# Will this change to a Trainium2 kernel pass its check?

The kernel runs 3 model parts in a row (qformer, siglip, santa) on the 8 cores of one Trainium2 chip. It is written with Tile and Bass and kept as a source tree under src/, which a build step joins into one file. The check builds it, runs it in the instruction-level simulator with the race detector on, and compares the outputs with a reference. The source before the change passes.

## The change

~~~diff
--- a/src/santa/layer.py
+++ b/src/santa/layer.py
@@ -9,8 +9,7 @@
         keys.turn(k, s, p, (3, 4, 5, 6))
 def new_tokens(k, p):
     with Section(k, "t_key") as s:
-        projections.new_key(k, s, p)
-        projections.new_value(k, s, p)
+        projections.new_token(k, s, p)
     k.stream.load(k.v_rows, (k.v_rows[:, :], p.v_new[:]), reads=[p.v_new])
     row = k.v_rows[:, :].unsqueeze(0)
     k.stream.load(p.v_nat, (p.v_nat[80:81, :, 3, :], row), reads=[k.v_rows])
--- a/src/santa/plan.py
+++ b/src/santa/plan.py
@@ -16,7 +16,7 @@
         self.res_give, self.res_got = p("t_res_give", [128, 16 * 12], BF), p("t_res_got", [128, 8, 24], BF)
         self.h = Gathered(p, "t_h", CUTS, 12)
         self.q_give, self.q_got = p("t_q_give", [128, 8, 24], BF), p("t_q_got", [128, 16, 24], BF)
-        self.b_k, self.b_q = Carried(p, "c_t_k", 1), Carried(p, "c_t_q", 2)
+        self.b_q, self.h_own = Carried(p, "c_t_q", 2), p("t_h_own", [128, 16, 12], BF)
         self.v_new = p("t_v_new", [12, 128], BF)
         self.pT = p("t_pT", [81, 4, 192], BF)
         self.diag = p("t_diag", [128, 3, 64], BF)
--- a/src/santa/projections.py
+++ b/src/santa/projections.py
@@ -3,23 +3,18 @@
 from src.santa.keys import view
 ALU = mybir.AluOpType
 ACT = mybir.ActivationFunctionType
-def new_key(k, s, p):
+def new_token(k, s, p):
     nc, pe = k.nc, s.pe
-    p.b_q.make(k, s, lambda j, i: p.w_q[j // 8][:, j % 8, 128 * i : 128 * i + 128], 16, "t_b_a", [(0, 2, 128, "t_b_q", 0)], 4)
-    s.dve.wait(p.b_k.make(k, s, lambda j, i: p.w_k[:, j, :], 16, "t_b_a", [(0, 1, 128, "t_b_k", 0)], 6))
     ps = k.arena.bank(2)[:, 0:12]
-    a = pe.did(chain(nc, ps, [(p.w_k[:, j, :], p.h.own(j)) for j in range(16)]))
+    a = pe.did(chain(nc, ps, [(p.w_k[:, j, :], p.h_own[:, j, :]) for j in range(16)]))
     s.dve.wait(a)
-    s.dve.did(nc.vector.tensor_scalar(view(p)[:, :, 320], ps, p.b_k.col(0), None, ALU.add))
-def new_value(k, s, p):
-    nc, pe = k.nc, s.pe
+    s.dve.did(nc.vector.tensor_scalar(view(p)[:, :, 320], ps, k.col("t_b_k"), None, ALU.add))
     ps = k.arena.bank(3)[0:12, 0:128]
-    chain(nc, ps, [(p.h.own(j), p.w_v[:, j, :]) for j in range(16)], stop=False)
-    bias = lambda j: k.col16("t_b_a", j).broadcast_to([128, 12])
-    chain(nc, ps, [(bias(j), p.w_v[:, j, :]) for j in range(16)], start=False, stop=False)
+    chain(nc, ps, [(p.h_own[:, j, :], p.w_v[:, j, :]) for j in range(16)], stop=False)
     a = pe.did(nc.tensor.matmul(ps, lhsT=k.consts.ones[0:1, 0:12], rhs=p.rows[:, 0:128], start=False, stop=True))
     s.act.wait(a)
     s.act.did(nc.scalar.copy(p.v_new[:], ps))
+    p.b_q.make(k, s, lambda j, i: p.w_q[j // 8][:, j % 8, 128 * i : 128 * i + 128], 16, "t_b_a", [(0, 2, 128, "t_b_q", 0)], 4)
 def queries(k, s, p):
     nc = k.nc
     marks = []
--- a/src/santa/residual.py
+++ b/src/santa/residual.py
@@ -10,6 +10,11 @@
         s.hand(give, s.dve.did(nc.vector.tensor_tensor(give[:], scaled, rstd, ALU.mult)))
     fill = [lambda s: tokens(12, 32)]
     layer_norm(k, s, y1T[:, :, 0:12], [first], 9, 7, 12, 1e-5, lambda lo, hi: wide("t_g_a", 12, lo, hi), 1, CUTS, emit, fill)
+    out = k.norm.out[:, 0:192].rearrange("p (j t) -> p j t", t=12)
+    rstd = k.norm.rstd[:, 0:12].unsqueeze(1).broadcast_to([128, 16, 12])
+    s.dve.did(nc.vector.tensor_tensor(out, out, rstd, ALU.mult))
+    s.dve.settle()
+    s.dve.did(nc.vector.tensor_tensor(p.h_own[:], out, wide("t_b_a", 12), ALU.add))
     s.pool.wait(first)
     give = p.res_give[:].rearrange("p (s b i) -> p i s b", b=12, i=2)
     for i, to, src in ((0, slice(0, 5), slice(0, 9, 2)), (0, slice(5, 8), slice(1, 6, 2)), (1, slice(0, 4), slice(1, 8, 2)), (1, slice(4, 8), slice(0, 7, 2))):
--- a/src/schedule.py
+++ b/src/schedule.py
@@ -100,22 +100,23 @@
         santa_load.loads(k, t, st, ("w_v",))
         siglip.out(k, s)
         st.after(s.x[1].all[1])
-        for name, tensor in (("k_past", t.k_nat), ("v_past", t.v_nat)):
-            santa_load.cache(k, name, tensor, st)
+        santa_load.cache(k, "k_past", t.k_nat, st)
         santa_load.loads(k, t, st, ("w_k",))
+        for i in range(2):
+            santa_load.half(k, st, "w_q", t.w_q, i)
         siglip.ffn(k, s)
         santa.turn_keys(k, t)
+        k.x.gather_rows("y0", k.y0_all[:, :], p.y0[:], behind=s.y.got[1])
         st.after(s.y.got[1])
-        for i in range(2):
-            santa_load.half(k, st, "w_q", t.w_q, i)
+        santa_load.half(k, st, "w_o", t.w_o, 0)
         last(k, s, t)
+        st.after(t.h.all[1])
+        santa_load.cache(k, "v_past", t.v_nat, st)
         santa.new_tokens(k, t)
         santa.queries_half(k, t)
         natural(k, "y1_rows", s.y1T, s.y1, 9, (6, 7))
-        k.x.gather_rows("y0", k.y0_all[:, :], p.y0[:], behind=t.q_got)
         st.after(t.q_got)
-        for i in range(2):
-            santa_load.half(k, st, "w_o", t.w_o, i)
+        santa_load.half(k, st, "w_o", t.w_o, 1)
         santa.attention_half(k, t)
         k.x.gather_rows("y1", k.y1_all[:, :], s.y1[:], behind=t.mix_all)
         store(k, k.outs[0], k.y0_all)
~~~

## Review

The diff moves w_q and v_past loads, splits w_o, moves the y0 gather, and replaces c_t_k with h_own. The hunk at line 100 of src/schedule.py comes first. Which order surrounds these loads, gathers and stages before the change?

~~~text
$ cat -n src/schedule.py | sed -n '60,135p'
60	    k = State(tc, ins, outs)
61	    m, st = k.memory, k.stream
62	    p, s, t = QformerPlan(m), SiglipPlan(m), SantaPlan(m)
63	    with tc.manual_schedule():
64	        halves = [*p.x, p.y, *s.x, s.y, t.h]
65	        names = ["k", "v", "mix0", "mix1", "y0", "s_mix", "y1", "t_res", "t_q", "t_mix", "t_y", *[n for h in halves for n in h.names()]]
66	        k.x = Exchanges(k, names, [*p.shared(), *s.shared(), *t.shared(), k.y0_all, k.y1_all])
67	        setup(k, p)
68	        qformer_load.first(k, p, st)
69	        qformer.self_half(k, p)
70	        st.after(p.mix_got[0])
71	        qformer_load.cross(k, p, st)
72	        qformer_load.later_vectors(k, k.stack3)
73	        more_vectors(k, "vectors3", k.nc.sync, k.stack3)
74	        qformer.first_out(k, p)
75	        extra = [*siglip_load.vectors(k, k.stack4), *santa_load.vectors(k, t, k.stack4)]
76	        more_vectors(k, "vectors4", k.nc.sync, k.stack4, extra)
77	        siglip_load.out_rest(k, st)
78	        qformer.cross_queries(k, p)
79	        st.after(p.v)
80	        qformer_load.late(k, p, st)
81	        qformer_load.ffn_weights(k, p, st)
82	        qformer.cross_half(k, p)
83	        st.after(p.mix_got[1])
84	        siglip_load.loads(k, s, st)
85	        qformer.second_out(k, p)
86	        st.after(p.x[1].all[1])
87	        siglip_load.rest_weights(k, s, st)
88	        qformer.ffn(k, p)
89	        pack(k, s)
90	        st.after(p.y.got[1])
91	        siglip_load.out_weights(k, s, st, slice(0, 4))
92	        between(k, p, s)
93	        st.after(s.x[0].all[1])
94	        siglip_load.out_weights(k, s, st, slice(4, 8))
95	        siglip_load.up_weights(k, s, st)
96	        siglip.attention(k, s)
97	        natural(k, "y0_rows", p.y0T, p.y0, 6, (3,))
98	        st.after(s.mix_got)
99	        siglip_load.down_weights(k, s, st)
100	        santa_load.loads(k, t, st, ("w_v",))
101	        siglip.out(k, s)
102	        st.after(s.x[1].all[1])
103	        for name, tensor in (("k_past", t.k_nat), ("v_past", t.v_nat)):
104	            santa_load.cache(k, name, tensor, st)
105	        santa_load.loads(k, t, st, ("w_k",))
106	        siglip.ffn(k, s)
107	        santa.turn_keys(k, t)
108	        st.after(s.y.got[1])
109	        for i in range(2):
110	            santa_load.half(k, st, "w_q", t.w_q, i)
111	        last(k, s, t)
112	        santa.new_tokens(k, t)
113	        santa.queries_half(k, t)
114	        natural(k, "y1_rows", s.y1T, s.y1, 9, (6, 7))
115	        k.x.gather_rows("y0", k.y0_all[:, :], p.y0[:], behind=t.q_got)
116	        st.after(t.q_got)
117	        for i in range(2):
118	            santa_load.half(k, st, "w_o", t.w_o, i)
119	        santa.attention_half(k, t)
120	        k.x.gather_rows("y1", k.y1_all[:, :], s.y1[:], behind=t.mix_all)
121	        store(k, k.outs[0], k.y0_all)
122	        store(k, k.outs[1], k.y1_all)
123	        santa.out_half(k, t)
124	        santa.store(k, t, outs[2])
125	        k.x.close()
~~~

The lines show that k_past and v_past followed s.x[1].all[1], w_q followed s.y.got[1], and w_o and the y0 gather followed t.q_got. The new tile t_h_own and the removed c_t_k come from the plan hunk. Where does src/santa/plan.py place t_h_own, v_past, w_o and their neighbours?

~~~text
$ cat -n src/santa/plan.py | sed -n '1,60p'
1	from src.common.arena import BF, F32
2	from src.common.carry import Carried
3	from src.common.halves import Gathered
4	CUTS = (0, 8, 16)
5	class Plan:
6	    def __init__(self, m):
7	        p = m.early.again().put
8	        self.w_k, self.w_v = p("t_w_k", [128, 16, 128], BF), p("t_w_v", [128, 16, 128], BF)
9	        self.w_q, self.w_o = ([p(f"t_{n}{i}", [128, 8, 256], BF) for i in range(2)] for n in ("w_q", "w_o"))
10	        p = m.kept.put
11	        self.rows = p("t_rows", [1, 128 + 256], BF)
12	        p = m.outs.again().put
13	        self.k_nat, self.v_nat = p("t_k_nat", [80, 12, 4, 128], BF), p("t_v_nat", [81, 12, 4, 128], BF)
14	        p = m.last.put
15	        self.kT = p("t_kT", [128, 12 * 321 + 48], BF)
16	        self.res_give, self.res_got = p("t_res_give", [128, 16 * 12], BF), p("t_res_got", [128, 8, 24], BF)
17	        self.h = Gathered(p, "t_h", CUTS, 12)
18	        self.q_give, self.q_got = p("t_q_give", [128, 8, 24], BF), p("t_q_got", [128, 16, 24], BF)
19	        self.b_k, self.b_q = Carried(p, "c_t_k", 1), Carried(p, "c_t_q", 2)
20	        self.v_new = p("t_v_new", [12, 128], BF)
21	        self.pT = p("t_pT", [81, 4, 192], BF)
22	        self.diag = p("t_diag", [128, 3, 64], BF)
23	        self.mix_give, self.mix_all = p("t_mix_give", [128, 192], BF), p("t_mix_all", [128, 8, 192], BF)
24	        self.y, self.y_all = p("t_y", [96, 256], BF), p("t_y_all", [96, 8, 256], BF)
25	    def shared(self):
26	        return [self.res_got, *self.h.all, self.q_got, self.mix_all, self.y_all]
~~~

The plan puts w_k, w_v, w_q and w_o in m.early.again(), k_nat and v_nat in m.outs.again(), and the Carried tiles in m.last. Where are the regions early, outs and last defined, and which plans put tiles in them?

~~~text
$ grep -rnE '\.(early|outs|last|kept|late|mid)\b|again\(|class (Arena|Region|Memory|Carried|Gathered|Stream|State|Exchanges|Norm)|def (again|put|bank)\b' src
src/schedule.py:24:class Memory:
src/schedule.py:26:        self.kept = a.region("kept", 25 * 1024)
src/schedule.py:27:        self.early = a.region("early", 42752)
src/schedule.py:28:        self.outs = a.region("outs", 24576)
src/schedule.py:32:        self.last = self.work.again(36 * 1024)
src/schedule.py:33:class State:
src/schedule.py:35:        self.tc, self.nc, self.ins, self.outs = tc, tc.nc, ins, outs
src/schedule.py:38:        put = m.kept.put
src/schedule.py:80:        qformer_load.late(k, p, st)
src/schedule.py:121:        store(k, k.outs[0], k.y0_all)
src/schedule.py:122:        store(k, k.outs[1], k.y1_all)
src/common/norm.py:6:class Norm:
src/common/halves.py:4:class Gathered:
src/common/arena.py:6:class Arena:
src/common/arena.py:28:    def bank(self, i, dtype=F32):
src/common/arena.py:31:class Region:
src/common/arena.py:34:    def put(self, name, shape, dtype):
src/common/arena.py:38:    def again(self, offset=0):
src/common/stream.py:7:class Stream:
src/common/exchange.py:2:class Exchanges:
src/common/carry.py:5:class Carried:
src/qformer/plan.py:11:        p = m.early.put
src/qformer/plan.py:16:        p = m.outs.put
src/qformer/plan.py:18:        p = m.kept.put
src/santa/plan.py:7:        p = m.early.again().put
src/santa/plan.py:10:        p = m.kept.put
src/santa/plan.py:12:        p = m.outs.again().put
src/santa/plan.py:14:        p = m.last.put
src/siglip/plan.py:13:        p = m.early.again(24576).put
src/siglip/plan.py:18:        p = m.kept.put
src/siglip/plan.py:21:        p = m.work.again().put
~~~

The grep shows Memory in src/schedule.py, with last as a second pass over work from offset 36 * 1024, and siglip reusing early from 24576. How large is work, what else lies beside it, and what do last() and State do?

~~~text
$ cat -n src/schedule.py | sed -n '1,60p'
1	from src.common.arena import BF, F32, Arena
2	from src.common.attend import Scratch
3	from src.common.consts import Consts
4	from src.common.exchange import Exchanges
5	from src.common.lines import Section
6	from src.common.norm import Norm
7	from src.common.rows_out import natural, store
8	from src.common.setup import more_vectors, setup
9	from src.common.stream import Stream
10	from src.common.warm import Warm
11	from src.common.vectors import Columns, Stack
12	from src.qformer import layer as qformer
13	from src.qformer import load as qformer_load
14	from src.qformer.plan import Plan as QformerPlan
15	from src.santa import layer as santa
16	from src.santa import load as santa_load
17	from src.santa import residual as santa_residual
18	from src.santa.plan import Plan as SantaPlan
19	from src.siglip import layer as siglip
20	from src.siglip import load as siglip_load
21	from src.siglip import residual as siglip_residual
22	from src.siglip.pack import pack
23	from src.siglip.plan import Plan as SiglipPlan
24	class Memory:
25	    def __init__(self, a):
26	        self.kept = a.region("kept", 25 * 1024)
27	        self.early = a.region("early", 42752)
28	        self.outs = a.region("outs", 24576)
29	        self.siglip = a.region("siglip", 29120)
30	        self.siglip_out = a.region("siglip_out", 20736)
31	        self.work = a.region("work", 62 * 1024)
32	        self.last = self.work.again(36 * 1024)
33	class State:
34	    def __init__(self, tc, ins, outs):
35	        self.tc, self.nc, self.ins, self.outs = tc, tc.nc, ins, outs
36	        self.arena = Arena(self.nc)
37	        self.memory = m = Memory(self.arena)
38	        put = m.kept.put
39	        self.sems = {n: tc.alloc_semaphore("line_" + n) for n in ("pe", "act", "dve", "pool")}
40	        self.consts, self.norm, self.attn = Consts(self, put), Norm(put), Scratch(put)
41	        self.stack, self.stack2, self.stack3, self.stack4 = (Stack(put, f"stack{i}", n) for i, n in enumerate((3, 19, 39, 100)))
42	        columns = Columns(self.stack, self.stack2, self.stack3, self.stack4)
43	        self.col, self.wide, self.cols, self.col16 = columns.col, columns.wide, columns.cols, columns.col16
44	        self.stream, self.warm = Stream(self), Warm(put, BF)
45	        self.y0_all = self.nc.dram_tensor("y0_all", [256, 768], BF)
46	        self.y1_all = self.nc.dram_tensor("y1_all", [256, 1152], BF)
47	        self.v_rows = self.nc.dram_tensor("v_rows", [12, 128], BF)
48	        self.w_rest = self.nc.dram_tensor("w_rest", [128, 1152], BF)
49	def between(k, p, s):
50	    with Section(k, "q_end") as sec:
51	        a = qformer.close(k, sec, p)
52	        siglip_residual.enter(k, sec, s, p.y0T, a)
53	    s.x[0].send(k)
54	def last(k, s, t):
55	    with Section(k, "s_end") as sec:
56	        santa_residual.enter(k, sec, t, s.y1T, siglip.close(k, sec, s))
57	    t.h.send(k)
58	    k.x.scatter("t_res", t.res_got[:], t.res_give[:].rearrange("p (s f) -> p s f", s=8))
59	def run(tc, ins, outs):
60	    k = State(tc, ins, outs)
~~~

The same grep places layer norm state in src/common/norm.py, and the residual hunk reads k.norm.out and k.norm.rstd after layer_norm has returned. What does the layer norm leave in out and rstd, on which engines, and does a bias or a partial width change these tiles before the added lines read them?

~~~text
$ cat -n src/common/norm.py | sed -n '1,75p'
1	from concourse import mybir
2	from src.common.arena import BF, F32
3	from src.common.matmul import chain
4	ALU = mybir.AluOpType
5	ACT = mybir.ActivationFunctionType
6	class Norm:
7	    def __init__(self, put):
8	        self.cen, self.out, self.sq = put("n_cen", [128, 288], F32), put("n_out", [128, 288], F32), put("n_sq", [128, 288], BF)
9	        self.near, self.rstd = put("n_near", [128, 288], BF), put("n_rstd", [128, 32], F32)
10	    def meet(self, s, bank, *more):
11	        s.dve.meet(self.near, self.cen, self.sq, self.out, self.rstd, bank, *more)
12	        s.act.meet(self.rstd, bank + 1)
13	        s.pool.meet(self.out, self.cen)
14	def total(k, ps, xb, r):
15	    def make(view):
16	        out = r[:] if view is None else view
17	        ins = k.nc.vector.tensor_tensor(out, ps, xb[:], ALU.add)
18	        return (out, ins) if view is None else ins
19	    return make
20	def layer_norm(k, s, x, ready, own, twice, width, eps, gain, bank, cuts, emit, fill=()):
21	    nc, norm, ones = k.nc, k.norm, k.consts.ones
22	    pe, act, dve, pool = s.pe, s.act, s.dve, s.pool
23	    n = own + twice
24	    view = lambda t, m: t[:, 0 : m * width].rearrange("p (j t) -> p j t", t=width)
25	    over = lambda ap, m: ap.unsqueeze(1).broadcast_to([128, m, width])
26	    cen, sq, out, rstd = view(norm.cen, own), view(norm.sq, own), view(norm.out, n), norm.rstd[:, 0:width]
27	    mean, var = (k.arena.bank(b)[:, 0:width] for b in (bank, bank + 1))
28	    fill, near = list(fill), x
29	    if callable(x):
30	        near, total = view(norm.near, own), x
31	        dve.wait(*ready)
32	        pe.wait(dve.did(total(near)))
33	        x, a = total(None)
34	        dve.wait(dve.did(a))
35	    else:
36	        pe.wait(*ready)
37	    if fill:
38	        fill.pop(0)(s)
39	    a = pe.did(chain(nc, mean, [(ones[:], near[:, j, :]) for j in [*range(own), *range(twice)]]))
40	    dve.wait(a)
41	    centered = dve.did(nc.vector.scalar_tensor_tensor(cen, over(mean, own), -1.0 / (128 * n), x, ALU.mult, ALU.add))
42	    pool.wait(centered)
43	    g = pool.did(nc.gpsimd.tensor_tensor(out[:, 0:own, :], cen, gain(0, own), ALU.mult))
44	    if twice:
45	        pool.settle()
46	        g = pool.did(nc.gpsimd.tensor_tensor(out[:, own:n, :], cen[:, 0:twice, :], gain(own, n), ALU.mult))
47	    dve.settle()
48	    a = dve.did(nc.vector.tensor_tensor(sq, cen, cen, ALU.mult))
49	    if fill:
50	        fill.pop(0)(s)
51	    pe.wait(a)
52	    a = pe.did(chain(nc, var, [(ones[:], sq[:, j, :]) for j in [*range(own), *range(twice)]]))
53	    act.wait(a)
54	    a = act.did(nc.scalar.activation(rstd, var, ACT.Ln, scale=1.0 / (128 * n), bias=k.consts.eps(eps)))
55	    act.wait(a)
56	    a = act.did(nc.scalar.activation(rstd, rstd, ACT.Exp, scale=-0.5))
57	    if fill:
58	        fill.pop(0)(s)
59	    dve.wait(a, g)
60	    for lo, hi in zip(cuts, cuts[1:]):
61	        emit(lo, hi, out[:, lo:hi, :], over(rstd, hi - lo))
~~~

Lines 59 to 61 of src/common/norm.py show DVE waiting for the Exp in rstd and the pool gain in out before emit; out keeps the product without rstd or bias, in F32, n * width wide. The residual hunk follows: which engine does emit use, and what scales and biases does it apply?

~~~text
$ cat -n src/santa/residual.py | sed -n '1,50p'
1	from concourse import mybir
2	from src.common.norm import layer_norm
3	from src.santa.plan import CUTS
4	ALU = mybir.AluOpType
5	def enter(k, s, p, y1T, tokens):
6	    nc, wide = k.nc, k.wide
7	    first = tokens(0, 12)
8	    def emit(lo, hi, scaled, rstd):
9	        give = p.h.give[p.h.part(lo)]
10	        s.hand(give, s.dve.did(nc.vector.tensor_tensor(give[:], scaled, rstd, ALU.mult)))
11	    fill = [lambda s: tokens(12, 32)]
12	    layer_norm(k, s, y1T[:, :, 0:12], [first], 9, 7, 12, 1e-5, lambda lo, hi: wide("t_g_a", 12, lo, hi), 1, CUTS, emit, fill)
13	    s.pool.wait(first)
14	    give = p.res_give[:].rearrange("p (s b i) -> p i s b", b=12, i=2)
15	    for i, to, src in ((0, slice(0, 5), slice(0, 9, 2)), (0, slice(5, 8), slice(1, 6, 2)), (1, slice(0, 4), slice(1, 8, 2)), (1, slice(4, 8), slice(0, 7, 2))):
16	        s.pool.settle()
17	        a = s.pool.did(nc.gpsimd.tensor_copy(give[:, i, to, :], y1T[:, src, 0:12]))
18	    s.hand(p.res_give, a)
~~~

The imports at line 5 of src/schedule.py place Section in src/common/lines.py, and the added lines use s.dve.did, s.dve.settle and no meet for t_h_own. What do did, wait, settle and meet do, and what does a later section's read of t_h_own wait for?

~~~text
$ cat -n src/common/lines.py | sed -n '1,75p'
1	import re
2	class Line:
3	    def __init__(self, engine, sem, psum):
4	        self.engine, self.sem, self.psum, self.n = engine, sem, psum, 0
5	    def did(self, ins):
6	        ins.then_inc(self.sem, 1)
7	        self.n += 1
8	        return self, self.n
9	    def wait(self, *marks):
10	        for line, n in marks:
11	            self.engine.wait_ge(line.sem, n)
12	    def meet(self, *tensors):
13	        tensors = [self.psum[t] if isinstance(t, int) else t for t in tensors]
14	        self.engine.clobber_nop([self.engine.lower_ap(t[:]) for t in tensors])
15	        self.engine.drain()
16	    def settle(self):
17	        if self.n:
18	            self.engine.wait_ge(self.sem, self.n)
19	class Section:
20	    def __init__(self, k, name):
21	        self.k, self.name, self.done, self.handed = k, name, {}, set()
22	        nc, psum = k.nc, k.arena.psum
23	        engines = {"pe": nc.tensor, "act": nc.scalar, "dve": nc.vector, "pool": nc.gpsimd}
24	        self.pe, self.act, self.dve, self.pool = (Line(e, k.sems[n], psum) for n, e in engines.items())
25	        self.lines = self.pe, self.act, self.dve, self.pool
26	    def hand(self, tensor, *marks):
27	        tensor = self.k.arena.psum[tensor] if isinstance(tensor, int) else tensor
28	        for line, n in marks:
29	            self.done.setdefault((line.sem, n), []).append(tensor[:])
30	        self.handed.add(tensor.name)
31	    def counted(self, sem, total, *tensors):
32	        self.done[(sem, total)] = [t[:] for t in tensors]
33	        self.handed.update(t.name for t in tensors)
34	    def __enter__(self):
35	        self.guard = self.k.tc.tile_critical(name=self.name, done=self.done)
36	        self.guard.__enter__()
37	        return self
38	    def __exit__(self, kind, value, trace):
39	        if kind is None:
40	            tensors = self.k.arena.tensors
41	            for line in self.lines:
42	                if not line.n:
43	                    continue
44	                body = " ".join(str(i) for i in self.k.nc.cur_bb.bb.instructions if str(i.engine) == str(line.engine.engine))
45	                named = dict.fromkeys(re.findall(r"sym_ap\(([^)]*)\)", body))
46	                rest = [tensors[n][:] for n in named if n in tensors and n not in self.handed]
47	                self.done.setdefault((line.sem, line.n), []).extend(rest)
48	        return self.guard.__exit__(kind, value, trace)
~~~

Residual lines 8 to 10 show emit on DVE through s.dve.did, reading out before the added in-place product with no settle between; Section lines 39 to 47 give unhanded tiles the engine's last mark. Open: t_h_own's bytes in work, this DVE overwrite, the bias vector, early loads and queue order. Which siglip tiles lie in work and early, and what does siglip meet?

~~~text
$ grep -rnE 'p\("|\bput|Gathered\(|meet\(|settle\(|def close|def ffn|Carried\(' src/siglip
src/siglip/layer.py:13:        k.attn.meet(s, ATTEND, p.mix_give, p.ext_give, p.qk, p.b_pack.cols)
src/siglip/layer.py:14:        s.act.meet(p.qk, p.v, p.b_pack.cols, 5)
src/siglip/layer.py:15:        s.pe.meet(p.w_qkv, *range(7))
src/siglip/layer.py:21:        k.norm.meet(s, 1, 0, p.r, *p.x[0].give, p.xb)
src/siglip/layer.py:22:        s.pe.meet(*p.w_o, 0, 1, 2)
src/siglip/layer.py:28:def ffn(k, p):
src/siglip/layer.py:30:        s.pe.meet(p.w_up, p.w_down, *range(7))
src/siglip/layer.py:31:        s.act.meet(p.hid, p.b_up.cols, *p.y.give, *range(6))
src/siglip/layer.py:32:        s.dve.meet(*p.y.give, 6)
src/siglip/layer.py:43:def close(k, s, p):
src/siglip/layer.py:44:    k.norm.meet(s, 1, 0, p.y1T, p.xb)
src/siglip/layer.py:45:    s.pe.meet(0, 1, 2)
src/siglip/plan.py:9:        p = m.siglip.put
src/siglip/plan.py:10:        self.w_qkv = p("s_w_qkv", [128, 9, 4, 108], BF)
src/siglip/plan.py:11:        self.w_up = p("s_w_up", [128, 9, 512], BF)
src/siglip/plan.py:12:        self.w_down = p("s_w_down", [128, 4, 1152], BF)
src/siglip/plan.py:13:        p = m.early.again(24576).put
src/siglip/plan.py:15:        self.up_rest, self.down_rest = p("s_up_rest", [128, 9, 208], BF), p("s_down_rest", [104, 2, 1152], BF)
src/siglip/plan.py:16:        p = m.siglip_out.put
src/siglip/plan.py:17:        self.w_o = [p("s_w_o0", [128, 4, 1152], BF), p("s_w_o1", [128, 5, 1152], BF)]
src/siglip/plan.py:18:        p = m.kept.put
src/siglip/plan.py:19:        self.y1T = p("s_y1T", [128, 9, 32], BF)
src/siglip/plan.py:20:        self.y1 = p("s_y1", [32, 1152], BF)
src/siglip/plan.py:21:        p = m.work.again().put
src/siglip/plan.py:22:        x0 = Gathered(p, "s_x0", CUTS, 32)
src/siglip/plan.py:23:        self.x = [x0, Gathered(p, "s_x1", CUTS, 32, x0.give)]
src/siglip/plan.py:24:        self.mix_got = p("s_mix_got", [128, 9, 32], BF)
src/siglip/plan.py:25:        self.b_pack, self.b_up, self.b_rest = Carried(p, "c_s_pack", 4), Carried(p, "c_s_up", 4), Carried(p, "c_s_rest", 2)
src/siglip/plan.py:26:        self.qk = p("s_qk", [108, 4, 256], BF)
src/siglip/plan.py:27:        self.v = p("s_v", [128, 2, 144], BF)
src/siglip/plan.py:28:        self.mix_give, self.ext_give = p("s_mix_give", [128, 8, 32], BF), p("s_ext_give", [40, 8, 32], BF)
src/siglip/plan.py:29:        self.r = p("s_r", [128, 9, 32], F32)
src/siglip/plan.py:30:        self.xb = p("s_xb", [128, 9, 32], F32)
src/siglip/plan.py:31:        self.hid, self.hid_rest = p("s_hid", [128, 4, 256], BF), p("s_hid_rest", [104, 2, 32], BF)
src/siglip/rest.py:12:        s.pe.meet(p.up_rest, p.down_rest, 4, 5, 6)
src/siglip/rest.py:13:        s.act.meet(p.hid_rest, p.b_rest.cols, 4, 5)
~~~

The siglip lines show norm.meet in close over the norm tiles, y1T and xb, and tiles in early from 24576 on; the sizes of x and y in work stay unread. Line 45 of norm.py settles before a second pool write, so how does the simulator's race detector treat two operations of one engine: does a write after a read need a semaphore wait?

~~~text
$ grep -rnE '(same.engine|in.order|pipelin|WAR\b|write.after.read|race.detect|back.to.back|overlap).*' docs
(library or docs, not printed)
~~~

The grep pointed to docs/trainium-docs/engines/02-vector-engine.md, lines 313 to 354, on same-engine order on the vector engine and on what the race detector reports. The product after emit in the residual hunk is unwaited. Do those lines require a semaphore for a write after a read on one vector queue, or for held instructions?

~~~text
$ cat -n docs/trainium-docs/engines/02-vector-engine.md | sed -n '311,358p'
(library or docs, not printed)
~~~

Lines 315 to 354 of that page speak of a same-engine read after write and of a hang; they do not settle a write after a read. The residual hunk has both kinds: out is settled before the bias, but unsettled after emit. Which same-engine pairs does the detector in lib/concourse report?

~~~text
$ grep -rnE '(WAR\b|write.after.read|same[ -]engine|same[ -]queue).*(race|order|detect|report|read|hazard|safe|wait)|(race|detector).*(WAR\b|same[ -]engine|in.order)' lib/concourse
(library or docs, not printed)
~~~

The grep in lib/concourse did not show the detector's rule; it listed notes on order and aliasing in other tools. The residual hunk's overwrite of out after emit, without a settle, still decides most. What do the docs say of write-after-read or same-engine pairs under the race detector?

~~~text
$ grep -rnE '[Ww]rite-after-read|\bWAR\b|[Rr]ace detector.*(engine|order|pair|read|write)|(unwaited|unordered) pair|[Ss]ame-engine.*(semaphore|wait|sync)' docs
(library or docs, not printed)
~~~

The docs grep did not print the detector's rule for a write after a read; it listed a line calling same-engine waits often required and one on Tile tracking such pairs. The bias width, work offsets, exchange and stream order remain open. What does the check report for the changed kernel?

## Verdict

1. The change keeps a biased copy of the norm in t_h_own, replaces c_t_k and the extra bias matmuls by it, and moves loads and the y0 gather.
2. Before, emit (residual.py:8-10) was the last DVE reader of n_out in s_end. norm.py:59 makes DVE wait for Exp and the Pool gain; lines 60-61 emit both cuts.
3. Now DVE overwrites n_out in place right after these reads. Line.did (lines.py:5-8) adds a semaphore increment and counts it, but does not wait; settle (16-18) waits, and there is none between emit and the overwrite. Section runs in tile_critical, where the kernel itself has to write the waits between the instructions of the body. The settle that was added stands only between the overwrite and the bias addition, so that read after write is closed.
4. t_h_own is not handed, so lines.py:39-47 give it DVE's last mark. This closes its later read.
5. w_q and w_o use 8192 to 24576 of early (plan.py:7-9: two tiles of 16*128*2, then four of 8*256*2); siglip reuses early from 24576. No overlap with siglip there.
6. Open: the t_b_a vector in wide, the offset of t_h_own against work, the gather and stream queue order, and b_q.make at the section's end.
7. The detector's rule for a same-engine write after read was not read. The unsettled overwrite weighs most and likely is reported as a race on n_out.

Forecast: data race.

## The check

~~~text
tile_stack_qformer_siglip_santa.py: 45 modules, 1533 lines
E   concourse.bass_interp.WorkerRaceCondition: Worker process crashed during simulation: 1 (exit code 1), 2 (exit code 1), 3 (exit code 1), 4 (exit code 1), 5 (exit code 1), 6 (exit code 1), 7 (exit code 1), 8 (exit code 1)
E   Worker 1 raised bass_rust.RaceCondition: Single-core race (core 0)
E   WRITE(timed_kernel/n_out_99) without proper synchronization with prior op READ(timed_kernel/n_out_99) which is DVE instruction #127, but this WRITE is only synchronized with DVE instructions through #126.
E   Prior Instruction I-2324 : DVE TensorTensor wait:S[line_pool]>=17 out=[dt.bfloat16@timed_kernel/t_h_give0_215_set:[[96, 128], [1, 96]]] in=[dt.float32@timed_kernel/n_out_99_set:[[288, 128], [1, 96]], dt.float32@timed_kernel/n_rstd_102_set:[[32, 128], [0, 8], [1, 12]]] op=AluOpType.mult  update:S[line_dve]++1 layer=timed_kernel
E   Current Instruction I-2326 : DVE TensorTensor out=[dt.float32@timed_kernel/n_out_99_set:[[288, 128], [1, 192]]] in=[dt.float32@timed_kernel/n_out_99_set:[[288, 128], [1, 192]], dt.float32@timed_kernel/n_rstd_102_set:[[32, 128], [0, 16], [1, 12]]] op=AluOpType.mult  update:S[line_dve]++1 layer=timed_kernel
E   Prior READ AP: PhysicalAccessPattern(ap=[[288, 128], [1, 96]], offset=0, dtype=dt.float32, dynamic_ap_info=None, memref='timed_kernel/n_out_99', memsetref='timed_kernel/n_out_99_set', shape_register=None, bass_ap=None)
E   Current WRITE AP: PhysicalAccessPattern(ap=[[288, 128], [1, 192]], offset=0, dtype=dt.float32, dynamic_ap_info=None, memref='timed_kernel/n_out_99', memsetref='timed_kernel/n_out_99_set', shape_register=None, bass_ap=None)
E   Shadow view of prior READ:442
E   Shadow view of current WRITE:416
E   Prior Instruction Traceback:
E     File "test_sim_stack_qformer_siglip_santa.py", line 1161, in test_tile_stack_qformer_siglip_santa
E       _rtest()
E     File "test_sim_stack_qformer_siglip_santa.py", line 867, in test_tile_stack_qformer_siglip_santa
E       _ret = tile_stack_qformer_siglip_santa_kernel(tc, ins, outs)
E     File "src/main.py:12, in tile_stack_qformer_siglip_santa_kernel
E       schedule__run(tc, ins, outs)
E     File "src/schedule.py:112, in schedule__run
E       schedule__last(k, s, t)
E     File "src/schedule.py:56, in schedule__last
E       santa_residual__enter(k, sec, t, s.y1T, siglip_layer__close(k, sec, s))
E     File "src/santa/residual.py:12, in santa_residual__enter
E       common_norm__layer_norm(k, s, y1T[:, :, 0:12], [first], 9, 7, 12, 1e-5, lambda lo, hi: wide("t_g_a", 12, lo, hi), 1, santa_plan__CUTS, emit, fill)
E     File "src/common/norm.py:61, in common_norm__layer_norm
E       emit(lo, hi, out[:, lo:hi, :], over(rstd, hi - lo))
E     File "src/santa/residual.py:10, in emit
E       s.hand(give, s.dve.did(nc.vector.tensor_tensor(give[:], scaled, rstd, santa_residual__ALU.mult)))
E   Current Instruction Traceback:
E     File "test_sim_stack_qformer_siglip_santa.py", line 1161, in test_tile_stack_qformer_siglip_santa
E       _rtest()
E     File "test_sim_stack_qformer_siglip_santa.py", line 867, in test_tile_stack_qformer_siglip_santa
E       _ret = tile_stack_qformer_siglip_santa_kernel(tc, ins, outs)
E     File "src/main.py:12, in tile_stack_qformer_siglip_santa_kernel
E       schedule__run(tc, ins, outs)
E     File "src/schedule.py:112, in schedule__run
E       schedule__last(k, s, t)
E     File "src/schedule.py:56, in schedule__last
E       santa_residual__enter(k, sec, t, s.y1T, siglip_layer__close(k, sec, s))
E     File "src/santa/residual.py:15, in santa_residual__enter
E       s.dve.did(nc.vector.tensor_tensor(out, out, rstd, santa_residual__ALU.mult))
E   caused by RuntimeError: in instruction I-2326: OpDebugInfo(OpDebugInfoData { op_name: None, tensorizer_id: None, filename: Some("tile_stack_qformer_siglip_santa.py"), lineno: Some(1182), bass_funcname: Some("santa_residual__enter"), kernel_name: Some("test_tile_stack_qformer_siglip_santa:timed_kernel"), 
E   (The other workers' errors are in this exception's `raised`, and on stderr.)
1 failed
~~~

## Finding the cause

The check reported a data race: the in-place WRITE of n_out at src/santa/residual.py:15 against the emit READ at line 10, both on DVE. Does a settle in front of the product let the check run to its end?

The message names a WRITE of n_out by I-2326, the in-place product at src/santa/residual.py:15, unordered with the READ of n_out by I-2324, the emit of t_h_give0 at line 10, DVE instruction #127; the WRITE is ordered only through #126. Both run on DVE. layer_norm ends by emitting each cut (src/common/norm.py:60-61), and each emit is counted through did; DVE does not wait for these counts before the product. Inside a tile_critical body Tile puts no wait between the body's own instructions either. The added product overwrites all 192 columns of out at once, while no wait orders it behind the read of columns 0 to 95. The settle that the change did add stands behind the product and covers only the bias addition. The added line with out as both output and input set it off.

~~~diff
--- a/src/santa/residual.py
+++ b/src/santa/residual.py
@@ -12,6 +12,7 @@
     layer_norm(k, s, y1T[:, :, 0:12], [first], 9, 7, 12, 1e-5, lambda lo, hi: wide("t_g_a", 12, lo, hi), 1, CUTS, emit, fill)
     out = k.norm.out[:, 0:192].rearrange("p (j t) -> p j t", t=12)
     rstd = k.norm.rstd[:, 0:12].unsqueeze(1).broadcast_to([128, 16, 12])
+    s.dve.settle()
     s.dve.did(nc.vector.tensor_tensor(out, out, rstd, ALU.mult))
     s.dve.settle()
     s.dve.did(nc.vector.tensor_tensor(p.h_own[:], out, wide("t_b_a", 12), ALU.add))
~~~

With the settle, DVE waits for both emits before it overwrites n_out, so the reported race should be gone and the check should likely pass. The exchange and stream order, the bias width and the work offsets were not read, so a later failure there remains possible.

~~~text
tile_stack_qformer_siglip_santa.py: 45 modules, 1534 lines
Relative error of output 0 in the simulator: 3.476e-03
Relative error of output 1 in the simulator: 4.519e-03
Relative error of output 2 in the simulator: 5.263e-03
1 passed
~~~

## Why

In section s_end, layer_norm ends by calling emit for each cut (src/common/norm.py:60-61), and each emit reads n_out on DVE into a t_h give tile. The change then overwrites n_out in place, also on DVE (src/santa/residual.py:15), with no wait on line_dve in between. The race detector named this WRITE against the READ by the emit of t_h_give0, DVE instruction #127; the WRITE was synchronized only through #126. Adding s.dve.settle() in front of the product was the sole edit, and that run passed, so the two runs isolate the missing wait. In these runs, DVE's overwrite of n_out right behind its own emit reads failed with no wait between them, and held when settle waited on line_dve for the count that includes those reads.

Read before the verdict: src/schedule.py:60-135, src/santa/plan.py:1-60, src/schedule.py:1-60, src/common/norm.py:1-75, src/santa/residual.py:1-50, src/common/lines.py:1-75, docs/trainium-docs/engines/02-vector-engine.md:311-358.
